# Will this change to a Trainium2 kernel pass its check?

The kernel runs 3 model parts in a row (whispd, granmoe, helium) on the 8 cores of one Trainium2 chip. It is written with Tile and Bass and kept as a source tree under src/, which a build step joins into one file. The check builds it, runs it in the instruction-level simulator with the race detector on, and compares the outputs with a reference. The source before the change passes.

## The change

~~~diff
--- a/src/common/exchange.py
+++ b/src/common/exchange.py
@@ -3,8 +3,10 @@
 from concourse.replica_groups import get_hbm_peer
 from src.common.dt import GROUP
 class Exchange:
-    def __init__(self, cc, dsts):
-        self.cc, self.dsts = cc, dsts
+    def __init__(self, k, cc, dsts):
+        self.k, self.cc, self.dsts = k, cc, dsts
+    def sent(self, name, spare):
+        self.k.marks[name] = self.k.nc.gpsimd.memset(spare, 0.0)
     def broadcast(self, src, hold=False, **pattern):
         [dst] = self.dsts
         inc = self.cc.remote_dma_broadcast_einops(dst, src, remote_sem=self.cc.sems[0], **pattern)
@@ -29,5 +31,5 @@
 @contextmanager
 def opened(k, *dsts, stream=None):
     with k.tc.collective(replica_groups=GROUP, shared_outs=list(dsts), sems=1, stream=stream) as cc:
-        yield Exchange(cc, list(dsts))
+        yield Exchange(k, cc, list(dsts))
 
--- a/src/common/norms.py
+++ b/src/common/norms.py
@@ -5,8 +5,7 @@
     k.nc.scalar.activation(out, out, ACT.Exp, scale=-0.5)
 def row_stats(k, x, pieces, stats, at=0):
     w = x.shape[1] // pieces
-    for i in range(pieces):
-        k.nc.vector.bn_stats(stats[:, at + i, :], x[:, i * w:(i + 1) * w])
+    return [k.nc.vector.bn_stats(stats[:, at + i, :], x[:, i * w:(i + 1) * w]) for i in range(pieces)][0]
 def scale(k, out, x, mv, rstd):
     k.nc.vector.tensor_scalar(out, x, mv[:, 0:1], rstd, ALU.subtract, ALU.mult)
 def center(k, out, x, stats, mv, rstd, eps):
--- a/src/common/stream.py
+++ b/src/common/stream.py
@@ -5,6 +5,10 @@
     buf: str
     src: object
     part: object = slice(None)
+def pieces(buf, src, width=256):
+    for at in range(0, src.shape[2], width):
+        cols = slice(at, at + width)
+        yield Load(buf, src[:, :, cols], (slice(None), slice(None), cols))
 class Gate(NamedTuple):
     mark: str
 class Stream:
--- a/src/helium/loads.py
+++ b/src/helium/loads.py
@@ -2,9 +2,8 @@
 def trig(k):
     for i, n in enumerate(("cos", "sin")):
         yield Load("trig", k.ins[f"helium_{n}"][:, :], slice(i, i + 1))
-def past(k):
-    for n in "kv":
-        yield Load(f"{n}past", k.ins[f"helium_{n}_past"][:, 0, :, :].rearrange("b s e -> s b e"))
+def past(k, n):
+    yield Load(f"{n}past", k.ins[f"helium_{n}_past"][:, 0, :, :].rearrange("b s e -> s b e"))
 def weights(k, names):
     for n in names:
         yield Load(f"hw{n}", k.ins[f"helium_w_{n}"][:, :].rearrange("(k p) n -> p k n", p=128))
--- a/src/helium/past.py
+++ b/src/helium/past.py
@@ -2,11 +2,11 @@
 from src.helium.config import B, E
 def zeros(k):
     k.nc.gpsimd.memset(k["qmask"][:], 0.0)
-def run(k, banks, which):
+def run(k, banks=(4, 5, 6)):
     nc = k.nc
-    for j, bank in zip(which, banks):
+    for j, bank in enumerate(banks):
         t = k.banks.tile(bank, (128, 8, E), BF16, "kT_ps")
         for i in range(8):
             nc.tensor.transpose(t[:, i, :], k["kpast"][:, 8 * j + i, :], k["ident"][:])
-        nc.vector.tensor_copy(k["kT"][:, 8 * j:8 * j + 8, :], t[:])
+        (nc.scalar.copy if j == 1 else nc.vector.tensor_copy)(k["kT"][:, 8 * j:8 * j + 8, :], t[:])
 
--- a/src/helium/plan.py
+++ b/src/helium/plan.py
@@ -3,18 +3,18 @@
 from src.helium.config import B, D, DT, E, G, N, OUT, PAST, UNIQUE
 BUFS = [
     Buf("hwq", (128, DT, G * E), BF16, "g_in", "h_qkv"),
-    Buf("hwk", (128, DT, E), BF16, "w_mix1", "h_qkv"),
-    Buf("hwv", (128, DT, E), BF16, "w_mix1", "h_qkv"),
+    Buf("hwk", (128, DT, E), BF16, "g_in", "h_qkv"),
+    Buf("hwv", (128, DT, E), BF16, "g_in", "h_qkv"),
     Buf("hwo", (128, DT, OUT), BF16, "g_in", "h_out"),
-    Buf("kpast", (PAST, B, E), BF16, "w_mix1", "w_sum"),
-    Buf("vpast", (PAST, B, E), BF16, "w_mix1", "h_attn"),
-    Buf("kT", (E, B, PAST), BF16, "w_mix2", "h_attn"),
+    Buf("kpast", (PAST, B, E), BF16, "g_in", "g_mix"),
+    Buf("vpast", (PAST, B, E), BF16, "g_in", "h_attn"),
+    Buf("kT", (E, B, PAST), BF16, "g_mix", "h_attn"),
     Buf("trig", (2, 64), BF16, "w_in", "g_exp"),
-    Buf("trig2", (2, 128), BF16, "w_sum", "w_sum"),
-    Buf("trig_col", (128, 2), F32, "w_sum", "w_sum"),
-    Buf("swap", (128, 128), F32, "w_sum", "w_sum"),
-    Buf("turn", (128, 128), F32, "w_sum", "h_qkv"),
-    Buf("ones_f", (128, 128), F32, "w_sum", "h_attn"),
+    Buf("trig2", (2, 128), BF16, "w_down", "w_down"),
+    Buf("trig_col", (128, 2), F32, "w_down", "w_down"),
+    Buf("swap", (128, 128), F32, "w_down", "w_down"),
+    Buf("turn", (128, 128), F32, "w_down", "h_qkv"),
+    Buf("ones_f", (128, 128), F32, "w_down", "h_attn"),
     Buf("hx", (128, UNIQUE, B), BF16, "h_in", "h_out"),
     Buf("hxg", (128, DT, N), BF16, "h_in", "h_qkv"),
     Buf("hsq", (128, UNIQUE, B), BF16, "h_in", "h_in"),
@@ -26,7 +26,7 @@
     Buf("hq", (E, N), BF16, "h_qkv", "h_attn"),
     Buf("hk", (E, N), BF16, "h_qkv", "h_attn"),
     Buf("hv", (N, E), BF16, "h_qkv", "h_attn"),
-    Buf("qmask", (E, 25 * N), BF16, "w_mix2", "h_attn"),
+    Buf("qmask", (E, 25 * N), BF16, "g_mix", "h_attn"),
     Buf("hprod", (E, N), F32, "h_attn", "h_attn"),
     Buf("hdiag", (N, N), BF16, "h_attn", "h_attn"),
     Buf("hnew", (N, N), BF16, "h_attn", "h_attn"),
--- a/src/schedule.py
+++ b/src/schedule.py
@@ -18,19 +18,16 @@
 def loads(k):
     yield from wloads.loads(k)
     yield Gate("mix1")
-    yield from hloads.past(k)
-    yield Gate("keys")
     yield from wloads.second(k)
-    yield Gate("mix2")
     for group in hconfig.VECTORS:
         yield from vectors.loads(k, group)
     yield from gloads.gates(k)
     yield from hloads.trig(k)
-    yield from gloads.loads(k, "g0 u0 d0")
-    yield from hloads.weights(k, "k")
-    yield Gate("low")
-    yield from gloads.loads(k, "g1 u1 d1 g2 u2 d2 g3 u3 d3")
-    yield from hloads.weights(k, "vqo")
+    yield from gloads.loads(k, "g0 u0 [mix2] d0 g1 u1 [low] d1 g2 u2 d2 g3 u3 d3")
+    yield from hloads.past(k, "k")
+    yield from hloads.weights(k, "qkv")
+    yield from hloads.past(k, "v")
+    yield from hloads.weights(k, "o")
 def setup(k):
     k.ids = ids.Ids(k.nc)
     k.vec = vectors.Vectors(k, GROUPS)
@@ -43,11 +40,13 @@
 def late_setup(k):
     g = k.nc.gpsimd
     masks.run(k)
+    qkv.clear_queries(k, "q")
+    g.memset(k["kB"][64:, :], 0.0)
     qkv.set_ones(k, k["v1"])
     g.memset(k["pT1"][:, :, 96:], 0.0)
     qkv.set_ones(k, k["cv0"])
     for m in ("mix1", "mix2"):
-        g.memset(k[m][64:128, 1, :], 0.0)
+        g.memset(k[m][64:, 1, :], 0.0)
     memory.twice(k)
     enter.residual(k)
 def self_attention(k, bg):
@@ -59,10 +58,12 @@
         self_attn.run(k, bg)
         k.stage("w_mix1")
         x.gather(k["mix1"][:], "R p a t -> S p R a t")
+        x.sent("mix1", k["mix1"][64:, 1, :])
     with opened(k, *memory.key_parts(k, 1), stream="keys") as x:
-        bg.step(7)
+        bg.step(4)
         x.to_pair(k.tc, memory.key_parts(k, 0), memory.ENGINES)
     k.vec.widen(wconfig.VECTORS[2], 6)
+    qkv.clear_queries(k, "cq")
     k.nc.gpsimd.memset(k["pT2"][:, :, 96:], 0.0)
 def cross_attention(k, bg):
     with opened(k, *memory.value_parts(k, 1), stream="values") as x:
@@ -70,39 +71,43 @@
             bg.drain()
             x.to_pair(k.tc, memory.value_parts(k, 0), memory.ENGINES)
         k.stage("w_out1")
-        out_proj.run(k, "mix1", "rx1", "woA", "woB", "xb1", "x_1", "h2", "h2T", "whispd_g_c", "whispd_b_c", fill)
+        out_proj.run(k, "rx1", "woA", "woB", "xb1", "x_1", "h2", "h2T", "whispd_g_c", "whispd_b_c", fill)
     with opened(k, k["rx2"][:]) as x:
         k.stage("w_cq")
         cross_attn.queries(k)
+        cross_attn.residual(k)
         select.run(k)
         k.stage("w_cross")
         cross_attn.run(k)
         k.stage("w_mix2")
         x.gather(k["mix2"][:], "R p a t -> S p R a t")
-    cross_attn.residual(k)
-    past.zeros(k)
-    past.run(k, (4, 5), (0, 1))
-    warm.run(k, 6, 6)
+        x.sent("mix2", k["mix2"][64:, 1, :])
+    warm.run(k, 14, 6)
 def feed_forward(k):
     with opened(k, k["rx3"][:]) as x:
         k.stage("w_out2")
-        out_proj.run(k, "mix2", "rx2", "wcoA", "wcoB", "xb2", "x_2", "h3", "h3T", "whispd_g_m", "whispd_b_m", lambda: past.run(k, (6,), (2,)))
+        out_proj.run(k, "rx2", "wcoA", "wcoB", "xb2", "x_2", "h3", "h3T", "whispd_g_m", "whispd_b_m", lambda: warm.run(k, 12, 6))
         k.nc.scalar.preload_act_table(ACT.Gelu_apprx_tanh)
         k.stage("w_up")
         ffn.up(k)
         k.nc.scalar.preload_act_table_set(norms.TABLES)
         k.stage("w_down")
+        k.vec.widen(hconfig.VECTORS[0], 0)
+        rope.make(k, 1)
         ffn.down(k)
         k.stage("w_sum")
-        x.gather(k["part"][:LOW, :], "R p d -> S p R d", hold=True)
+        x.gather(k["part"][:LOW, :], "R p d -> S p R d")
+        x.sent("low", k["part"][:LOW, 0:2])
     with opened(k, k["rx3b"][:], stream="side") as x:
         x.gather(k["part"][LOW:, :], "R p d -> S p R d")
-    k.vec.widen(hconfig.VECTORS[0], 2)
-    rope.make(k, 3)
-    warm.run(k, 12, 0)
+    warm.run(k, 18, 2)
 def whispd(k):
     bg = Background(memory.units(k))
-    enter.run(k)
+    warm.run(k, 12, 7)
+    found = enter.stats(k)
+    k.stream.advance()
+    bg.step(3)
+    enter.run(k, *found)
     k.vec.widen(wconfig.VECTORS[1], 4)
     self_attention(k, bg)
     cross_attention(k, bg)
@@ -119,6 +124,8 @@
     with opened(k, k["rx6"][:], stream="side") as x:
         x.scatter(k["yb"][:], "R (S t) d -> S (R t) d")
     k.nc.scalar.preload_act_table_set(norms.TABLES)
+    past.zeros(k)
+    past.run(k)
     result.high(k, 1)
     result.rows(k, 2)
     genter.own_rows(k, 3)
@@ -138,7 +145,7 @@
         x.gather(k["hmix"][:], "R p n -> S p R n")
     gresult.store(k)
     henter.natural(k)
-    warm.run(k, 8, 1)
+    warm.run(k, 10, 1)
     with opened(k, k["rx9"][:]) as x:
         k.stage("h_out")
         out.run(k)
--- a/src/whispd/cross_attn.py
+++ b/src/whispd/cross_attn.py
@@ -2,17 +2,16 @@
 from src.common.dt import ALU, F32, XY
 from src.whispd.config import COLS, HALF, SCALE
 from src.whispd.mix import divide, turn
-from src.whispd.qkv import V, project
-from src.whispd.self_attn import head
+from src.whispd.qkv import V, project, split_queries
 def residual(k):
     k.nc.gpsimd.tensor_tensor(k["xb2"][:], k["x_1"][:], k["bco_row"][:], ALU.add)
 def queries(k):
-    for j, (name, cols, rows) in enumerate((("cqA", slice(0, 128), 128), ("cqB", slice(128, COLS), 64))):
+    for j, (cols, rows) in enumerate(((slice(0, 128), 128), (slice(128, COLS), 64))):
         ps = k.banks.tile(j, (rows, HALF), F32, "cq_ps")
         project(k, ps[:], k["wcq"], cols, k["h2T"], slice(0, HALF))
-        k.nc.vector.tensor_scalar(k[name][:], ps[:], k.vec.col("whispd_b_cq", j, rows), None, ALU.add)
+        split_queries(k, "cq", ps, j, "whispd_b_cq")
 def keys(k, h, j, at, n):
-    return (k[f"ckB{j}"][0:64, :] if h == 2 else k[f"ckA{j}"][64 * h:64 * h + 64, :])[:, at:at + n]
+    return k[f"ck{'B' if h == 2 else 'A'}{j}"][:, at:at + n]
 class Heads:
     def __init__(self, k):
         self.k, self.scored = k, 0
@@ -23,7 +22,7 @@
         k = self.k
         s = k.banks.tile(2 * (self.scored % 2), (HALF, 2, 512), F32, "s2_ps")
         for n in range(2):
-            mm = k.nc.tensor.matmul(s[:, n, :384], head(k, "cqA", "cqB", h), keys(k, h, j, n * 384, 384), start=True, stop=True)
+            mm = k.nc.tensor.matmul(s[:, n, :384], k[f"cq{h}"][:], keys(k, h, j, n * 384, 384), start=True, stop=True)
             if j:
                 k.marks.setdefault("keys", mm)
         k.nc.vector.reduce_max(self.part[:, self.scored:self.scored + 1], s[:, :, :384], axis=XY)
@@ -37,7 +36,7 @@
         softmax.shift(k, st[:], k["diag2"][:, h:h + 1, :].to_broadcast([HALF, 4, HALF]), 128, start=True)
         for i in range(4):
             j, t = divmod(4 * n + i, 6)
-            k.nc.tensor.matmul(st[:, i, :], keys(k, h, j, t * 128, 128), head(k, "cqA", "cqB", h), start=False, stop=i == 3)
+            k.nc.tensor.matmul(st[:, i, :], keys(k, h, j, t * 128, 128), k[f"cq{h}"][:], start=False, stop=i == 3)
         softmax.exp(k, k["pT2"][:, 12 * h + 4 * n:12 * h + 4 * n + 4, :HALF], st[:], SCALE)
     def mix(self, h, n):
         k = self.k
--- a/src/whispd/enter.py
+++ b/src/whispd/enter.py
@@ -15,15 +15,18 @@
                 k.nc.vector.tensor_scalar(hT[:, c, :], t[:, i, :], g, b, ALU.mult, ALU.add)
             else:
                 k.nc.scalar.activation(hT[:, c, :], t[:, i, :], ACT.Identity, bias=b, scale=g)
-def run(k):
-    x, h = k["x2"], k["h1"]
+def stats(k):
+    x = k["x2"]
     mv = k.small.tile([HALF, 2, 2], F32, name="mv_in")
     rstd = k.small.tile([HALF, 2], F32, name="rs_in")
     for i in range(2):
-        stats = k.small.tile([HALF, 2, 6], F32, name=f"st_in{i}")
-        norms.row_stats(k, x[:, i, :], 2, stats)
-        k.nc.vector.bn_aggr(mv[:, i, :], stats[:])
+        st = k.small.tile([HALF, 2, 6], F32, name=f"st_in{i}")
+        k.marks.setdefault("x", norms.row_stats(k, x[:, i, :], 2, st))
+        k.nc.vector.bn_aggr(mv[:, i, :], st[:])
     norms.rsqrt(k, rstd[:], mv[:, :, 1], eps(k, LN_EPS, HALF))
+    return mv, rstd
+def run(k, mv, rstd):
+    x, h = k["x2"], k["h1"]
     for i in range(2):
         norms.scale(k, h[:, i, :], x[:, i, :], mv[:, i, :], rstd[:, i:i + 1])
     turn(k, [h[:, i, :] for i in range(2)], k["h1T"], "whispd_g_a", "whispd_b_a", (0, 1), HALF)
--- a/src/whispd/loads.py
+++ b/src/whispd/loads.py
@@ -1,5 +1,5 @@
 from src.common import vectors
-from src.common.stream import Load
+from src.common.stream import Gate, Load, pieces
 from src.whispd.config import COLS, HALF, KT, LOW, VECTORS
 def wide(w):
     return w[:, :].rearrange("(p c) n -> p c n", c=KT)
@@ -17,14 +17,15 @@
     yield Load("x2", x[:2 * LOW, :].rearrange("(i t) d -> t i d", i=2), slice(0, LOW))
     yield Load("x2", x[2 * LOW:, :].rearrange("(i t) d -> t i d", i=2), slice(LOW, HALF))
     yield from vectors.loads(k, inward)
+    yield Gate("x")
+    yield Load("mem0", mem[:, :3, :])
     for n in "qk":
         yield Load(f"w{n}", wide(w[n]))
     yield from vectors.loads(k, qk)
     yield Load("wv", wide(w["v"]))
     yield row(k, "v", 1)
-    for i in range(2):
-        yield Load(f"mem{i}", mem[:, 3 * i:3 * i + 3, :])
     yield Load("wck", wide(w["ck"]))
+    yield Load("mem1", mem[:, 3:, :])
     yield row(k, "o", HALF)
     yield Load("wcv", wide(w["cv"]))
     yield row(k, "cv", 1)
@@ -35,8 +36,8 @@
 def second(k):
     yield row(k, "co", HALF)
     for part, src in zip("AB", heads(k.ins["whispd_w_co"])):
-        yield Load(f"wco{part}", src)
+        yield from pieces(f"wco{part}", src)
     yield row(k, "down", HALF)
     for n in ("up", "down"):
-        yield Load(f"w{n}", rows(k.ins[f"whispd_w_{n}"]))
+        yield from pieces(f"w{n}", rows(k.ins[f"whispd_w_{n}"]))
 
--- a/src/whispd/out_proj.py
+++ b/src/whispd/out_proj.py
@@ -5,7 +5,7 @@
 from src.common.gemm import chain
 from src.whispd.config import D, GROUPS, HALF, LN_EPS
 from src.whispd.enter import turn
-def run(k, mark, rx, wA, wB, residual, x, h, hT, gain, bias, fill):
+def run(k, rx, wA, wB, residual, x, h, hT, gain, bias, fill):
     mine = k[rx][:].rearrange("p (g h) a t -> p h g a t", h=2)[:, bass.ds(k.ids.pe % 2, 1), :, :, :]
     mine = mine.rearrange("p o g a t -> p (o g) a t")
     stats = k.small.tile([HALF, 2, 6], F32, name=f"st_{x}")
@@ -16,8 +16,7 @@
         ps = k.banks.tile(n, (HALF, 384), F32, "o_ps")
         pairs = [(mine[:, g, 0, :], k[wA][:, g, cols]) for g in range(GROUPS)]
         pairs += [(mine[0:64, g, 1, :], k[wB][:, g, cols]) for g in range(GROUPS)]
-        first = chain(k, ps[:], pairs)
-        k.marks.setdefault(mark, first)
+        chain(k, ps[:], pairs)
         k.nc.vector.tensor_tensor(k[x][:, cols], ps[:], k[residual][:, cols], ALU.add)
         norms.row_stats(k, k[x][:, cols], 1, stats, n)
     fill()
--- a/src/whispd/plan.py
+++ b/src/whispd/plan.py
@@ -7,10 +7,9 @@
     Buf("h1T", (128, KT, 2 * HALF), BF16, "w_in", "w_qkv"),
     *[Buf(n, (128, KT, COLS), BF16, "w_in", "w_qkv") for n in ("wq", "wk", "wv")],
     Buf("bv_row", (1, COLS), BF16, "w_in", "w_qkv"),
-    Buf("qA", (128, HALF), BF16, "w_qkv", "w_self"),
-    Buf("qB", (64, HALF), BF16, "w_qkv", "w_self"),
+    *[Buf(f"q{h}", (128, HALF), BF16, "w_in", "w_self") for h in range(3)],
     Buf("kA", (128, 2 * HALF), BF16, "w_qkv", "w_self"),
-    Buf("kB", (64, 2 * HALF), BF16, "w_qkv", "w_self"),
+    Buf("kB", (128, 2 * HALF), BF16, "w_in", "w_self"),
     Buf("v1", (HALF, 2, HEADS, E + 1), BF16, "w_in", "w_self"),
     *[Buf(n, (HALF, 2, HALF), BF16, "w_in", "w_self") for n in ("mask", "maskT")],
     Buf("diag1", (HALF, 3, HALF), BF16, "w_self", "w_self"),
@@ -22,7 +21,7 @@
     Buf("woB", (64, 4, D), BF16, "w_in", "w_out1"),
     *[Buf(n, (HALF, D), BF16, "w_in", "w_up") for n in ("bo_row", "bco_row", "bdown_row")],
     Buf("xb1", (HALF, D), F32, "w_in", "w_out1"),
-    Buf("x_1", (HALF, D), F32, "w_out1", "w_mix2"),
+    Buf("x_1", (HALF, D), F32, "w_out1", "w_cq"),
     Buf("h2", (HALF, D), BF16, "w_out1", "w_out1"),
     Buf("h2T", (128, KT, HALF), BF16, "w_out1", "w_cq"),
     *[Buf(n, (128, KT, COLS), BF16, "w_in", {"wcq": "w_cq", "wck": "w_out1", "wcv": "w_cross"}[n]) for n in ("wcq", "wck", "wcv")],
@@ -33,8 +32,7 @@
     Buf("bck2", (128, 1), F32, "w_in", "w_out1"),
     *[Buf(f"{n}{i}", (128, S // 2), BF16, "w_in", "w_cross") for n in ("ckA", "ckB") for i in range(2)],
     *[Buf(f"cv{i}", (128, 6, HEADS, E + 1), BF16, "w_in", "w_cross") for i in range(2)],
-    Buf("cqA", (128, HALF), BF16, "w_cq", "w_cross"),
-    Buf("cqB", (64, HALF), BF16, "w_cq", "w_cross"),
+    *[Buf(f"cq{h}", (128, HALF), BF16, "w_in", "w_cross") for h in range(3)],
     Buf("diag2", (HALF, 3, HALF), BF16, "w_cross", "w_cross"),
     Buf("pT2", (128, 36, 128), BF16, "w_mix1", "w_cross"),
     Buf("mixn2", (HALF, COLS), BF16, "w_cross", "w_cross"),
@@ -42,7 +40,7 @@
     Buf("rx2", (128, 8, 2, HALF), BF16, "w_in", "w_out2"),
     Buf("wcoA", (128, 4, D), BF16, "w_in", "w_out2"),
     Buf("wcoB", (64, 4, D), BF16, "w_in", "w_out2"),
-    Buf("xb2", (HALF, D), F32, "w_mix2", "w_out2"),
+    Buf("xb2", (HALF, D), F32, "w_cq", "w_out2"),
     Buf("x_2", (HALF, D), F32, "w_out2", "w_up"),
     Buf("h3", (HALF, D), BF16, "w_out2", "w_out2"),
     Buf("h3T", (128, KT, HALF), BF16, "w_out2", "w_up"),
--- a/src/whispd/qkv.py
+++ b/src/whispd/qkv.py
@@ -11,17 +11,24 @@
     chain(k, ps, ((hT, w[:, c, :]) for c, hT in enumerate(hT_tiles)), first=False)
 def project(k, ps, w, cols, hT, tokens):
     chain(k, ps, ((w[:, c, cols], hT[:, c, tokens]) for c in range(KT)))
+def clear_queries(k, name):
+    for h in range(3):
+        k.nc.gpsimd.memset(k[f"{name}{h}"][slice(64, 128) if h != 1 else slice(0, 64), :], 0.0)
+def split_queries(k, name, ps, part, bias):
+    for h in ((0, 1), (2,))[part]:
+        rows = slice(64, 128) if h == 1 else slice(0, 64)
+        k.nc.vector.tensor_scalar(k[f"{name}{h}"][rows, :], ps[rows, :], k.vec.col(bias, part)[rows, :], None, ALU.add)
 def run(k):
     nc, hT = k.nc, k["h1T"]
     own, both = bass.ds(k.ids.pe % 2 * HALF, HALF), slice(0, 2 * HALF)
     a = k.banks.tile(0, (128, 3 * HALF), F32, "qkA_ps")
     b = k.banks.tile(1, (64, 3 * HALF), F32, "qkB_ps")
-    for ps, cols, part, rows in ((a, slice(0, 128), "A", 128), (b, slice(128, COLS), "B", 64)):
-        i = 0 if part == "A" else 1
+    for j, (ps, cols) in enumerate(((a, slice(0, 128)), (b, slice(128, COLS)))):
         project(k, ps[:, :HALF], k["wq"], cols, hT, own)
         project(k, ps[:, HALF:], k["wk"], cols, hT, both)
-        nc.vector.tensor_scalar(k["q" + part][:], ps[:, :HALF], k.vec.col("whispd_b_q", i, rows), None, ALU.add)
-        nc.vector.tensor_scalar(k["k" + part][:], ps[:, HALF:], k.vec.col("whispd_b_k", i, rows), None, ALU.add)
+        split_queries(k, "q", ps[:, :HALF], j, "whispd_b_q")
+        rows = 64 if j else 128
+        nc.vector.tensor_scalar(k["kB" if j else "kA"][:rows, :], ps[:, HALF:], k.vec.col("whispd_b_k", j, rows), None, ALU.add)
     v = k.banks.tile(2, (HALF, 2, COLS), F32, "v_ps")
     for i in range(2):
         make_values(k, v[:, i, :], [hT[:, c, i * HALF:(i + 1) * HALF] for c in range(KT)], k["wv"], k["bv_row"])
--- a/src/whispd/self_attn.py
+++ b/src/whispd/self_attn.py
@@ -1,14 +1,14 @@
-from src.common import softmax
+from src.common import softmax, warm
 from src.common.dt import F32
 from src.whispd.config import HALF, SCALE
 from src.whispd.mix import divide, turn
 from src.whispd.qkv import V
-def head(k, a, b, h):
-    return k[b][:, :] if h == 2 else k[a][64 * h:64 * h + 64, :]
+def keys(k, h):
+    return k["kB" if h == 2 else "kA"]
 def scores(k, h, mx):
     ps = k.banks.tile(h, (HALF, 2 * HALF), F32, "s1_ps")
     k.nc.tensor.matmul(ps[:], k["ident"][:HALF, :HALF], k["mask"][:].rearrange("p i t -> p (i t)"), start=True, stop=False)
-    k.nc.tensor.matmul(ps[:], head(k, "qA", "qB", h), head(k, "kA", "kB", h), start=False, stop=True)
+    k.nc.tensor.matmul(ps[:], k[f"q{h}"][:], keys(k, h)[:], start=False, stop=True)
     softmax.row_max(k, mx[:, h:h + 1], ps[:])
     softmax.neg_diag(k, k["diag1"][:, h, :], mx[:, h:h + 1], HALF)
 def weights(k, h):
@@ -16,7 +16,7 @@
     k.nc.tensor.matmul(st[:], k["ident"][:HALF, :HALF], k["maskT"][:], start=True, stop=False)
     softmax.shift(k, st[:], k["diag1"][:, h:h + 1, :].to_broadcast([HALF, 2, HALF]), HALF, start=False)
     for i in range(2):
-        k.nc.tensor.matmul(st[:, i, :], head(k, "kA", "kB", h)[:, i * HALF:(i + 1) * HALF], head(k, "qA", "qB", h), start=False, stop=i == 1)
+        k.nc.tensor.matmul(st[:, i, :], keys(k, h)[:, i * HALF:(i + 1) * HALF], k[f"q{h}"][:], start=False, stop=i == 1)
     softmax.exp(k, k["pT1"][:, 2 * h:2 * h + 2, :HALF], st[:], SCALE)
 def mix(k, h, bank):
     pv = k.banks.tile(bank, (128, V), F32, "pv1_ps")
@@ -27,13 +27,15 @@
     mx = k.small.tile([HALF, 3], F32, name="max1")
     for h in range(3):
         scores(k, h, mx)
-    bg.step(2)
+    bg.step()
     weights(k, 0)
     weights(k, 1)
+    bg.step()
     mix(k, 0, 3)
     weights(k, 2)
     mix(k, 1, 0)
     bg.step()
     mix(k, 2, 1)
+    warm.run(k, 2, 4)
     turn(k, k["mix1"], k["mixn1"], (3, 2))
 
~~~

## Review

The change moves buffers between stages, drops and adds gates and sets marks named x, low, mix1 and mix2 at new places. In which order do the old stages, gates, collectives and background units follow one another in lines 1 to 80 of src/schedule.py?

~~~text
$ cat -n src/schedule.py | sed -n '1,80p'
1	from concourse.mybir import EngineType
2	from src.common import consts, ids, norms, stream, vectors, warm
3	from src.common.background import Background
4	from src.common.dt import ACT
5	from src.common.exchange import opened
6	from src.common.stream import Gate
7	from src.granmoe import config as gconfig, enter as genter, experts, loads as gloads, plan as gplan, result as gresult, select
8	from src.helium import attn, config as hconfig, enter as henter, loads as hloads, out, past, plan as hplan, qkv as hqkv, rope
9	from src.whispd import config as wconfig, cross_attn, enter, ffn, loads as wloads, masks, memory, out_proj, plan, qkv, result, self_attn
10	from src.whispd.config import LOW
11	STAGES = ["w_in", "w_qkv", "w_self", "w_mix1", "w_out1", "w_cq", "w_cross", "w_mix2", "w_out2", "w_up", "w_down", "w_sum",
12	          "g_in", "g_exp", "g_mix", "h_in", "h_qkv", "h_attn", "h_mix", "h_out", "end"]
13	GROUPS = [*wconfig.VECTORS, *hconfig.VECTORS]
14	SHARDS = {**wconfig.SHARDS, **gconfig.SHARDS, **hconfig.SHARDS}
15	def bufs():
16	    small = [*consts.bufs("w_in", "end"), *ids.bufs("w_in", "end"), *vectors.bufs(GROUPS, "w_in", "h_in")]
17	    return [*small, *plan.BUFS, *gplan.BUFS, *hplan.BUFS]
18	def loads(k):
19	    yield from wloads.loads(k)
20	    yield Gate("mix1")
21	    yield from hloads.past(k)
22	    yield Gate("keys")
23	    yield from wloads.second(k)
24	    yield Gate("mix2")
25	    for group in hconfig.VECTORS:
26	        yield from vectors.loads(k, group)
27	    yield from gloads.gates(k)
28	    yield from hloads.trig(k)
29	    yield from gloads.loads(k, "g0 u0 d0")
30	    yield from hloads.weights(k, "k")
31	    yield Gate("low")
32	    yield from gloads.loads(k, "g1 u1 d1 g2 u2 d2 g3 u3 d3")
33	    yield from hloads.weights(k, "vqo")
34	def setup(k):
35	    k.ids = ids.Ids(k.nc)
36	    k.vec = vectors.Vectors(k, GROUPS)
37	    k.stream = stream.Stream(k, loads(k))
38	    k.stage("w_in")
39	    k.nc.scalar.preload_act_table_set(norms.TABLES)
40	    consts.make(k)
41	    ids.load(k)
42	    k.vec.widen(wconfig.VECTORS[0])
43	def late_setup(k):
44	    g = k.nc.gpsimd
45	    masks.run(k)
46	    qkv.set_ones(k, k["v1"])
47	    g.memset(k["pT1"][:, :, 96:], 0.0)
48	    qkv.set_ones(k, k["cv0"])
49	    for m in ("mix1", "mix2"):
50	        g.memset(k[m][64:128, 1, :], 0.0)
51	    memory.twice(k)
52	    enter.residual(k)
53	def self_attention(k, bg):
54	    with opened(k, k["rx1"][:]) as x:
55	        late_setup(k)
56	        k.stage("w_qkv")
57	        qkv.run(k)
58	        k.stage("w_self")
59	        self_attn.run(k, bg)
60	        k.stage("w_mix1")
61	        x.gather(k["mix1"][:], "R p a t -> S p R a t")
62	    with opened(k, *memory.key_parts(k, 1), stream="keys") as x:
63	        bg.step(7)
64	        x.to_pair(k.tc, memory.key_parts(k, 0), memory.ENGINES)
65	    k.vec.widen(wconfig.VECTORS[2], 6)
66	    k.nc.gpsimd.memset(k["pT2"][:, :, 96:], 0.0)
67	def cross_attention(k, bg):
68	    with opened(k, *memory.value_parts(k, 1), stream="values") as x:
69	        def fill():
70	            bg.drain()
71	            x.to_pair(k.tc, memory.value_parts(k, 0), memory.ENGINES)
72	        k.stage("w_out1")
73	        out_proj.run(k, "mix1", "rx1", "woA", "woB", "xb1", "x_1", "h2", "h2T", "whispd_g_c", "whispd_b_c", fill)
74	    with opened(k, k["rx2"][:]) as x:
75	        k.stage("w_cq")
76	        cross_attn.queries(k)
77	        select.run(k)
78	        k.stage("w_cross")
79	        cross_attn.run(k)
80	        k.stage("w_mix2")
~~~

The change adds the pieces helper to src/common/stream.py, next to Load and Gate. How does the stream issue its loads, on which queue, and what does a Gate wait for?

~~~text
$ cat -n src/common/stream.py | sed -n '1,40p'
1	from typing import NamedTuple
2	from src.common import order
3	RING = 24
4	class Load(NamedTuple):
5	    buf: str
6	    src: object
7	    part: object = slice(None)
8	class Gate(NamedTuple):
9	    mark: str
10	class Stream:
11	    def __init__(self, k, loads):
12	        self.k, self.loads, self.next, self.count = k, list(loads), 0, 0
13	        self.held = None
14	        self.sems = [k.tc.alloc_semaphore(f"load{i}") for i in range(RING)]
15	    def advance(self):
16	        k = self.k
17	        while self.next < len(self.loads):
18	            one = self.loads[self.next]
19	            if isinstance(one, Gate):
20	                if one.mark not in k.marks:
21	                    return
22	                self.held = k.marks[one.mark]
23	                self.next += 1
24	                continue
25	            if not k.arena.open(one.buf):
26	                return
27	            first = self.next
28	            while self.next < len(self.loads) and getattr(self.loads[self.next], "buf", None) == one.buf:
29	                self.next += 1
30	            self.issue(self.loads[first:self.next])
31	    def issue(self, parts):
32	        k, sem = self.k, self.sems[self.count % RING]
33	        self.count += 1
34	        tile = k[parts[0].buf]
35	        with k.tc.tile_critical(name=f"load_{parts[0].buf}", done={(sem, 16 * len(parts)): [tile[:]]}) as section:
36	            for one in parts:
37	                k.nc.sync.dma_start(out=tile[one.part], in_=one.src).then_inc(sem, 16)
38	        if self.held is not None:
39	            order.after(k, section, self.held, "loads wait for the exchange")
40	            self.held = None
~~~

src/common/stream.py lines 16 to 40 issue adjacent loads of one tile as a tile_critical with 16 counts per part on one of 24 semaphores, and pass the held mark to order.after. In src/common/exchange.py the change adds the method sent that writes a memset after a gather. What do gather, hold, to_pair and opened do before the change?

~~~text
$ cat -n src/common/exchange.py | sed -n '1,32p'
1	from contextlib import contextmanager
2	from concourse import bass, mybir
3	from concourse.replica_groups import get_hbm_peer
4	from src.common.dt import GROUP
5	class Exchange:
6	    def __init__(self, cc, dsts):
7	        self.cc, self.dsts = cc, dsts
8	    def broadcast(self, src, hold=False, **pattern):
9	        [dst] = self.dsts
10	        inc = self.cc.remote_dma_broadcast_einops(dst, src, remote_sem=self.cc.sems[0], **pattern)
11	        self.cc.wait_inc(self.cc.sems[0], inc, acquire=[dst], block_collective=hold)
12	    def gather(self, src, pattern, hold=False):
13	        self.broadcast(src, hold, repeat=pattern)
14	    def scatter(self, src, pattern, hold=False):
15	        self.broadcast(src, hold, rearrange=pattern)
16	    def to_pair(self, tc, srcs, engines):
17	        sem = self.cc.sems[0]
18	        for arm in tc.SwitchCoreId([mybir.EngineType.Pool], n=128):
19	            peer = get_hbm_peer(arm.pa)
20	            self.cc.remote_dma_fused([
21	                bass.RemoteDMATransfer(
22	                    dma_engine_mask=mask & peer.peer_dma_mask,
23	                    srcs=[src],
24	                    dsts=[bass.Dst(dst, rid=peer.peer_routing_id, pnc=peer.peer_pid, write_sem=sem.sem)],
25	                )
26	                for dst, src, mask in zip(self.dsts, srcs, engines, strict=True)
27	            ])
28	        self.cc.wait_inc(sem, sum(e.bit_count() for e in engines), acquire=self.dsts)
29	@contextmanager
30	def opened(k, *dsts, stream=None):
31	    with k.tc.collective(replica_groups=GROUP, shared_outs=list(dsts), sems=1, stream=stream) as cc:
32	        yield Exchange(cc, list(dsts))
~~~

src/schedule.py builds the background units from memory.units, and the change steps them 3 times before enter.run and changes later steps from 2, 1, 7 to 1, 1, 1, 4. What do the units in src/whispd/memory.py read and write, and in which order?

~~~text
$ cat -n src/whispd/memory.py | sed -n '1,50p'
1	from src.common import transpose
2	from src.common.dt import ACT, BF16, F32
3	from src.common.gemm import chain
4	from src.whispd.config import COLS, E, KT
5	from src.whispd.qkv import make_values
6	TILES = 6
7	RING = (4, 5, 6, 7)
8	def turn(k, i, bank):
9	    t = k.banks.tile(bank, (128, KT, 128), BF16, "memT_ps")
10	    transpose.blocks(k, t, k[f"mem{i // 3}"][:, i % 3, :], range(KT), 128)
11	    out = k["memT"][:, :, i * 128:(i + 1) * 128]
12	    (k.nc.scalar.copy if i < 4 else k.nc.vector.tensor_copy)(out, t[:])
13	def keys(k, n, part, bank):
14	    cols = slice(n * 384, (n + 1) * 384)
15	    ps = k.banks.tile(bank, (128, 384), F32, "ck_ps")
16	    if part == 0:
17	        chain(k, ps[:], ((k["wck"][:, c, 0:128], k["memT"][:, c, cols]) for c in range(KT)))
18	        k.nc.scalar.activation(k["ckA0"][:, cols], ps[:], ACT.Identity, bias=k.vec.col("whispd_b_ck"))
19	    else:
20	        chain(k, ps[:], ((k["wck2"][:, c, :], k["memT"][:, c, cols]) for c in range(KT)))
21	        k.nc.scalar.activation(k["ckB0"][:, cols], ps[:], ACT.Identity, bias=k["bck2"][:])
22	def twice(k):
23	    for j in range(2):
24	        k.nc.gpsimd.tensor_copy(k["wck2"][:, :, 64 * j:64 * j + 64], k["wck"][:, :, 128:COLS])
25	    k.nc.gpsimd.tensor_copy(k["bck2"][0:64, :], k.vec.col("whispd_b_ck", 1, 64))
26	    k.nc.gpsimd.tensor_copy(k["bck2"][64:128, :], k.vec.col("whispd_b_ck", 1, 64))
27	def values(k, i, bank):
28	    ps = k.banks.tile(bank, (128, COLS), F32, "cv_ps")
29	    make_values(k, ps[:], [k["memT"][:, c, i * 128:(i + 1) * 128] for c in range(KT)], k["wcv"], k["bcv_row"])
30	    k.nc.scalar.copy(k["cv0"][:, i, :, :E], ps[:].rearrange("p (h e) -> p h e", e=E))
31	def units(k):
32	    ring = 0
33	    for n in range(2):
34	        for i in range(3 * n, 3 * n + 3):
35	            turn(k, i, RING[ring % 4])
36	            ring += 1
37	            yield
38	        for part in range(2):
39	            keys(k, n, part, RING[ring % 4])
40	            ring += 1
41	            yield
42	    for i in range(TILES):
43	        values(k, i, RING[ring % 4])
44	        ring += 1
45	        yield
46	ENGINES = (0x00FF, 0xFF00)
47	def key_parts(k, j):
48	    return [k[f"ck{n}{j}"][:] for n in "AB"]
49	def value_parts(k, j):
50	    return [k[f"cv{j}"][:, s, :, :] for s in (slice(0, 3), slice(3, 6))]
~~~

The change moves buffers between stages, and the stream only issues a load whose buffer is open. Which buffers and spans does src/whispd/plan.py hold?

~~~text
$ cat -n src/whispd/plan.py | sed -n '1,59p'
1	from src.common.arena import Buf
2	from src.common.dt import BF16, F32
3	from src.whispd.config import COLS, D, E, HALF, HEADS, KT, LOW, S
4	BUFS = [
5	    Buf("x2", (HALF, 2, D), BF16, "w_in", "w_in"),
6	    Buf("h1", (HALF, 2, D), BF16, "w_in", "w_in"),
7	    Buf("h1T", (128, KT, 2 * HALF), BF16, "w_in", "w_qkv"),
8	    *[Buf(n, (128, KT, COLS), BF16, "w_in", "w_qkv") for n in ("wq", "wk", "wv")],
9	    Buf("bv_row", (1, COLS), BF16, "w_in", "w_qkv"),
10	    Buf("qA", (128, HALF), BF16, "w_qkv", "w_self"),
11	    Buf("qB", (64, HALF), BF16, "w_qkv", "w_self"),
12	    Buf("kA", (128, 2 * HALF), BF16, "w_qkv", "w_self"),
13	    Buf("kB", (64, 2 * HALF), BF16, "w_qkv", "w_self"),
14	    Buf("v1", (HALF, 2, HEADS, E + 1), BF16, "w_in", "w_self"),
15	    *[Buf(n, (HALF, 2, HALF), BF16, "w_in", "w_self") for n in ("mask", "maskT")],
16	    Buf("diag1", (HALF, 3, HALF), BF16, "w_self", "w_self"),
17	    Buf("pT1", (HALF, 6, 128), BF16, "w_in", "w_self"),
18	    Buf("mixn1", (HALF, COLS), BF16, "w_self", "w_self"),
19	    Buf("mix1", (128, 2, HALF), BF16, "w_in", "w_mix1"),
20	    Buf("rx1", (128, 8, 2, HALF), BF16, "w_in", "w_out1"),
21	    Buf("woA", (128, 4, D), BF16, "w_in", "w_out1"),
22	    Buf("woB", (64, 4, D), BF16, "w_in", "w_out1"),
23	    *[Buf(n, (HALF, D), BF16, "w_in", "w_up") for n in ("bo_row", "bco_row", "bdown_row")],
24	    Buf("xb1", (HALF, D), F32, "w_in", "w_out1"),
25	    Buf("x_1", (HALF, D), F32, "w_out1", "w_mix2"),
26	    Buf("h2", (HALF, D), BF16, "w_out1", "w_out1"),
27	    Buf("h2T", (128, KT, HALF), BF16, "w_out1", "w_cq"),
28	    *[Buf(n, (128, KT, COLS), BF16, "w_in", {"wcq": "w_cq", "wck": "w_out1", "wcv": "w_cross"}[n]) for n in ("wcq", "wck", "wcv")],
29	    Buf("bcv_row", (1, COLS), BF16, "w_in", "w_cross"),
30	    *[Buf(f"mem{i}", (128, 3, D), BF16, "w_in", "w_mix1") for i in range(2)],
31	    Buf("memT", (128, KT, S // 2), BF16, "w_in", "w_cross"),
32	    Buf("wck2", (128, KT, 128), BF16, "w_in", "w_out1"),
33	    Buf("bck2", (128, 1), F32, "w_in", "w_out1"),
34	    *[Buf(f"{n}{i}", (128, S // 2), BF16, "w_in", "w_cross") for n in ("ckA", "ckB") for i in range(2)],
35	    *[Buf(f"cv{i}", (128, 6, HEADS, E + 1), BF16, "w_in", "w_cross") for i in range(2)],
36	    Buf("cqA", (128, HALF), BF16, "w_cq", "w_cross"),
37	    Buf("cqB", (64, HALF), BF16, "w_cq", "w_cross"),
38	    Buf("diag2", (HALF, 3, HALF), BF16, "w_cross", "w_cross"),
39	    Buf("pT2", (128, 36, 128), BF16, "w_mix1", "w_cross"),
40	    Buf("mixn2", (HALF, COLS), BF16, "w_cross", "w_cross"),
41	    Buf("mix2", (128, 2, HALF), BF16, "w_in", "w_mix2"),
42	    Buf("rx2", (128, 8, 2, HALF), BF16, "w_in", "w_out2"),
43	    Buf("wcoA", (128, 4, D), BF16, "w_in", "w_out2"),
44	    Buf("wcoB", (64, 4, D), BF16, "w_in", "w_out2"),
45	    Buf("xb2", (HALF, D), F32, "w_mix2", "w_out2"),
46	    Buf("x_2", (HALF, D), F32, "w_out2", "w_up"),
47	    Buf("h3", (HALF, D), BF16, "w_out2", "w_out2"),
48	    Buf("h3T", (128, KT, HALF), BF16, "w_out2", "w_up"),
49	    Buf("xb3", (HALF, D), F32, "w_up", "w_down"),
50	    Buf("wup", (128, KT, D), BF16, "w_in", "w_up"),
51	    Buf("wdown", (128, KT, D), BF16, "w_in", "w_down"),
52	    Buf("hidT", (128, KT, HALF), BF16, "w_up", "w_down"),
53	    Buf("part", (HALF, D), BF16, "w_in", "w_sum"),
54	    Buf("y0Tb", (128, KT, 64), BF16, "g_mix", "g_mix"),
55	    Buf("y0", (128, D), BF16, "g_mix", "g_mix"),
56	    Buf("y0b", (64, D), BF16, "g_mix", "g_mix"),
57	    Buf("rx3", (LOW, 8, D), BF16, "w_mix2", "g_in"),
58	    Buf("rx3b", (HALF - LOW, 8, D), BF16, "w_mix2", "g_mix"),
59	]
~~~

src/whispd/memory.py lines 31 to 45 give ten units before the values, and the new steps 3, 1, 1, 1 and 4 likely reach ten too. Open hazards: the bracketed gates in gloads.loads, the new memsets behind a send. Does src/granmoe/loads.py accept bracketed names?

~~~text
$ cat -n src/granmoe/loads.py | sed -n '1,11p'
1	from src.common.stream import Gate, Load
2	def loads(k, parts):
3	    names = {"g": "gate", "u": "up", "d": "down"}
4	    for part in parts.split():
5	        if part[0] == "[":
6	            yield Gate(part[1:-1])
7	            continue
8	        src = k.ins[f"granmoe_w_{names[part[0]]}"][int(part[1]), :, :].rearrange("(k p) f -> p k f", p=128)
9	        yield Load("w" + part, src)
10	def gates(k):
11	    yield Load("gates", k.ins["granmoe_gates"][:, :])
~~~

src/granmoe/loads.py lines 5 to 7 turn a bracketed name into a Gate, so that hazard is closed. Which spans do the expert weights, gates, rx5, rx6 and the other granmoe buffers have in src/granmoe/plan.py?

~~~text
$ cat -n src/granmoe/plan.py | sed -n '1,26p'
1	from src.common.arena import Buf
2	from src.common.dt import BF16, F32
3	from src.granmoe.config import D, DT, F, FT, ROWS, T, UNIQUE
4	FROM = ("w_in", "w_mix1", "w_mix2", "w_up")
5	BUFS = [
6	    *[Buf(f"wg{e}", (128, DT, F), BF16, FROM[e], "g_exp") for e in range(4)],
7	    *[Buf(f"wu{e}", (128, DT, F), BF16, FROM[e], "g_exp") for e in range(4)],
8	    *[Buf(f"wd{e}", (128, FT, D), BF16, FROM[e], "g_exp") for e in range(4)],
9	    Buf("gates", (T, 4), BF16, "w_in", "g_exp"),
10	    Buf("xT", (128, UNIQUE, T), BF16, "g_in", "h_in"),
11	    Buf("xgT", (128, DT, T), BF16, "g_in", "g_exp"),
12	    Buf("sqT", (128, UNIQUE, T), BF16, "g_in", "g_exp"),
13	    Buf("rstd_g", (T, 1), F32, "g_exp", "g_exp"),
14	    Buf("weight", (T, 4), F32, "g_exp", "g_exp"),
15	    *[Buf(f"{n}{i}", (T, F), BF16, "g_exp", "g_exp") for n in ("sg", "hid") for i in range(2)],
16	    *[Buf(f"ehT{i}", (128, FT, T), BF16, "g_exp", "g_exp") for i in range(2)],
17	    Buf("yb", (T, D), BF16, "g_exp", "g_mix"),
18	    Buf("y5", (128, DT, 24), BF16, "g_mix", "g_mix"),
19	    Buf("rx5", (128, 8, DT * 24), BF16, "w_sum", "h_in"),
20	    Buf("rx6", (128, D), BF16, "g_exp", "h_mix"),
21	    Buf("sel16", (T, ROWS), BF16, "w_in", "g_mix"),
22	    Buf("sum16", (128, ROWS), BF16, "w_in", "h_mix"),
23	    Buf("x16", (ROWS, 768), BF16, "g_mix", "h_mix"),
24	    Buf("y16", (ROWS, D), BF16, "g_mix", "h_mix"),
25	    Buf("rx7", (T, D), BF16, "g_exp", "end"),
26	]
~~~

wd0, wg1 and wu1 open at w_in and w_mix1 in src/granmoe/plan.py lines 4 to 8. src/common/stream.py line 35 hands its semaphore to tile_critical with a done map, and src/common/exchange.py line 31 opens tc.collective. Which files and lines in lib/concourse define tile_critical, collective, wait_inc, add_manual_dep and remote_dma_broadcast_einops?

~~~text
$ grep -rnE 'def (tile_critical|collective|wait_inc|add_manual_dep|remote_dma_broadcast_einops|remote_dma_fused|alloc_semaphore)\b' lib/concourse
(library or docs, not printed)
~~~

The new sent writes a source after its send, and the change drops hold on part. The grep pointed to lib/concourse/tile.py line 727 for wait_inc. What does block_collective change?

~~~text
$ cat -n lib/concourse/tile.py | sed -n '640,719p'
(library or docs, not printed)
~~~

Line 716 of lib/concourse/tile.py ties block_collective to a wait executed by Pool. What do lines 575 to 640 demand of sends, sources and slots?

~~~text
$ cat -n lib/concourse/tile.py | sed -n '561,640p'
(library or docs, not printed)
~~~

Lines 632 to 636 of tile.py give a send without local_sem a Tile completion semaphore, so the memset in sent likely waits for the own send to read its source. The new code assigns low, mix1, mix2 and sets x. Which lines in src/ set or read marks, advance the stream or hold, so that no second setter of low remains?

~~~text
$ grep -rnE 'marks|advance\(|hold=|order\.(after|behind)|def step|def drain|def tile\(|qA|qB|cqA|cqB|head\(|row_stats|warm\.run|past\.' src
src/schedule.py:83:    past.zeros(k)
src/schedule.py:84:    past.run(k, (4, 5), (0, 1))
src/schedule.py:85:    warm.run(k, 6, 6)
src/schedule.py:89:        out_proj.run(k, "mix2", "rx2", "wcoA", "wcoB", "xb2", "x_2", "h3", "h3T", "whispd_g_m", "whispd_b_m", lambda: past.run(k, (6,), (2,)))
src/schedule.py:97:        x.gather(k["part"][:LOW, :], "R p d -> S p R d", hold=True)
src/schedule.py:102:    warm.run(k, 12, 0)
src/schedule.py:118:        x.gather(k["y5"][:].rearrange("p c t -> p (c t)"), "R p n -> S p R n", hold=True)
src/schedule.py:141:    warm.run(k, 8, 1)
src/common/ctx.py:8:        self.marks = {}
src/common/ctx.py:13:        self.stream.advance()
src/common/banks.py:6:    def tile(self, bank, shape, dtype, name):
src/common/stream.py:15:    def advance(self):
src/common/stream.py:20:                if one.mark not in k.marks:
src/common/stream.py:22:                self.held = k.marks[one.mark]
src/common/stream.py:39:            order.after(k, section, self.held, "loads wait for the exchange")
src/common/exchange.py:8:    def broadcast(self, src, hold=False, **pattern):
src/common/exchange.py:12:    def gather(self, src, pattern, hold=False):
src/common/exchange.py:14:    def scatter(self, src, pattern, hold=False):
src/common/background.py:4:    def step(self, count=1):
src/common/background.py:7:    def drain(self):
src/common/norms.py:6:def row_stats(k, x, pieces, stats, at=0):
src/whispd/cross_attn.py:10:    for j, (name, cols, rows) in enumerate((("cqA", slice(0, 128), 128), ("cqB", slice(128, COLS), 64))):
src/whispd/cross_attn.py:26:            mm = k.nc.tensor.matmul(s[:, n, :384], head(k, "cqA", "cqB", h), keys(k, h, j, n * 384, 384), start=True, stop=True)
src/whispd/cross_attn.py:28:                k.marks.setdefault("keys", mm)
src/whispd/cross_attn.py:40:            k.nc.tensor.matmul(st[:, i, :], keys(k, h, j, t * 128, 128), head(k, "cqA", "cqB", h), start=False, stop=i == 3)
src/whispd/plan.py:10:    Buf("qA", (128, HALF), BF16, "w_qkv", "w_self"),
src/whispd/plan.py:11:    Buf("qB", (64, HALF), BF16, "w_qkv", "w_self"),
src/whispd/plan.py:36:    Buf("cqA", (128, HALF), BF16, "w_cq", "w_cross"),
src/whispd/plan.py:37:    Buf("cqB", (64, HALF), BF16, "w_cq", "w_cross"),
src/whispd/enter.py:24:        norms.row_stats(k, x[:, i, :], 2, stats)
src/whispd/self_attn.py:6:def head(k, a, b, h):
src/whispd/self_attn.py:11:    k.nc.tensor.matmul(ps[:], head(k, "qA", "qB", h), head(k, "kA", "kB", h), start=False, stop=True)
src/whispd/self_attn.py:19:        k.nc.tensor.matmul(st[:, i, :], head(k, "kA", "kB", h)[:, i * HALF:(i + 1) * HALF], head(k, "qA", "qB", h), start=False, stop=i == 1)
src/whispd/out_proj.py:20:        k.marks.setdefault(mark, first)
src/whispd/out_proj.py:22:        norms.row_stats(k, k[x][:, cols], 1, stats, n)
src/granmoe/enter.py:14:                k.marks.setdefault("low", sums(k, ps[:, i, h, :], k["rx3"], 3 * j + i, h, LOW))
~~~

granmoe/enter.py line 14 sets low by setdefault, so the memset stays. Exact first-fit offsets, banks.py and warm.py were not read and stay open. Does the changed kernel pass the check?

## Verdict

1. The change moves loads, spans and background units, pads queries to 128 rows, drops hold on part, and holds loads behind new marks.
2. Source overwrite: sent writes mix1, mix2 and part after their sends. These sends use no local_sem; tile.py lines 632 to 641 and 710 to 712 let a dependent wait until the source is read, so the memset likely waits. This risk weighs most.
3. Load order: wloads.second, vectors, gates and trig precede [mix2] and open at w_in, so w_out1 issues them before rope.make at w_down. The low setdefault in granmoe/enter.py line 14 keeps the memset. Each mark needs earlier loads, so no cycle appears.
4. Padding: clear_queries and split_queries cover complementary rows; rows 64 to 127 of kB are cleared, and memory.py lines 22 to 26 fill both halves of wck2 and bck2, from which lines 20 and 21 write all rows of ckB0, so zero rows meet finite keys.
5. Units: 3+1+1+1+4 equals 2+1+7, so all key units precede to_pair.
6. Hold: by tile.py lines 611 to 615 a ready signal waits, among others, for the arrivals announced so far on the slots of the previous collective with its token, save those it settled.
7. Space: exact offsets stay open, as do banks.py and warm.py, which were not read. Bank tiles in memory.py end inside their functions. The open points weigh little.

Forecast: passes.

## The check

~~~text
tile_stack_whispd_granmoe_helium.py: 47 modules, 1308 lines
Relative error of output 0 in the simulator: 4.667e-03
Relative error of output 1 in the simulator: 4.865e-03
Relative error of output 2 in the simulator: 5.770e-03
1 passed
~~~

## What the pass rests on

The verdict passes came true: three relative errors up to 5.770e-03 and 1 passed. Among the choices of the change, the zero halves of the padded query tiles are new, because scores now contract over 128 rows. What does the check report once the clearing of cq0, cq1 and cq2 in src/schedule.py is absent?

The clear_queries call for cq in self_attention guards the 64 rows of cq0, cq1 and cq2 that split_queries leaves unwritten. The changed cross_attn.py multiplies all 128 rows of a query tile with all 128 rows of ckA0, ckA1, ckB0 or ckB1, so those rows must be zero to keep the other head, or the second copy in ckB, out of the score. The cq buffers live from w_in to w_cross, so no other planned buffer shares their bytes before the read. Without the memsets the first score matmul on cq0 should read rows 64 to 127 that nothing has written.

~~~diff
--- a/src/schedule.py
+++ b/src/schedule.py
@@ -63,7 +63,6 @@
         bg.step(4)
         x.to_pair(k.tc, memory.key_parts(k, 0), memory.ENGINES)
     k.vec.widen(wconfig.VECTORS[2], 6)
-    qkv.clear_queries(k, "cq")
     k.nc.gpsimd.memset(k["pT2"][:, :, 96:], 0.0)
 def cross_attention(k, bg):
     with opened(k, *memory.value_parts(k, 1), stream="values") as x:
~~~

Bad read: the build should pass, and the simulator should stop at a cross attention score matmul in src/whispd/cross_attn.py with a message that bytes of cq0 are uninitialized, not with a race or a deadlock.

~~~text
tile_stack_whispd_granmoe_helium.py: 47 modules, 1307 lines
E   concourse.bass_interp.WorkerFailure: Worker process crashed during simulation: 1 (exit code 1), 2 (exit code 1), 3 (exit code 1), 4 (exit code 1), 5 (exit code 1), 6 (exit code 1), 7 (exit code 1), 8 (exit code 1)
E   Worker 1 raised RuntimeError: Attempt to read data for sbuf tensor cq0_966 (id: 87) accessed memory that's partially uninitialized [len(self.mem_ids) = 180]
E   caused by RuntimeError: in instruction I-2828: OpDebugInfo(OpDebugInfoData { op_name: None, tensorizer_id: None, filename: Some("tile_stack_whispd_granmoe_helium.py"), lineno: Some(814), bass_funcname: Some("whispd_cross_attn__Heads.scores"), kernel_name: Some("test_tile_stack_whispd_granmoe_helium:timed_kernel"), 
E   (The other workers' errors are in this exception's `raised`, and on stderr.)
1 failed
~~~

## Why

In the passing version, split_queries in src/whispd/qkv.py writes 64 rows of each of cq0, cq1 and cq2, and clear_queries sets the other 64 to zero. The score matmuls in src/whispd/cross_attn.py contract all 128 rows, and the zero rows cancel the other head's keys in ckA0 and ckA1, or the second copy in ckB0 and ckB1. With the cq clearing removed, all 8 workers crashed; worker 1 stopped in Heads.scores because cq0 was partially uninitialized. That run shows the need to write the rest of cq0, not the value zero; cq1, cq2, the moved spans, load gates, memsets after sends and dropped hold were not isolated. The cross-attention score matmuls read only written query rows before the change and in the version that passed; in the failing run a read reached unwritten ones.

Read before the verdict: src/schedule.py:1-80, src/common/stream.py:1-40, src/common/exchange.py:1-32, src/whispd/memory.py:1-50, src/whispd/plan.py:1-59, src/granmoe/loads.py:1-11, src/granmoe/plan.py:1-26, lib/concourse/tile.py:640-719, lib/concourse/tile.py:561-640.
